# Will this change to a Trainium2 kernel pass its check?

The kernel runs 3 model parts in a row (siglip, confl, internlm) on the 8 cores of one Trainium2 chip. It is written with Tile and Bass and kept as a source tree under src/, which a build step joins into one file. The check builds it, runs it in the instruction-level simulator with the race detector on, and compares the outputs with a reference. The source before the change passes.

## The change

~~~diff
--- a/src/common/exchange.py
+++ b/src/common/exchange.py
@@ -3,7 +3,6 @@
     return nc.gpsimd.remote_dma_broadcast_einops(out, src, remote_sem=sem, local_sem=s.sent, repeat="R p f -> S p R f")
 def scatter(nc, s, out, src, sem):
     return nc.gpsimd.remote_dma_broadcast_einops(out, src, remote_sem=sem, local_sem=s.sent, rearrange="R (S i) u f -> S (R i) u f")
-def credit(nc, s, sem, *bufs):
-    i = nc.gpsimd.remote_sem_update_broadcast(sem, s.sent, release=list(bufs))
-    assert i.ins.remote_sem_inc() == ARRIVE, i.ins.remote_sem_inc()
+def prepare(nc, s):
+    nc.gpsimd.remote_sem_update_broadcast(s.hello, s.sent, release=[])
 
--- a/src/common/sems.py
+++ b/src/common/sems.py
@@ -1,12 +1,12 @@
 LOCAL = """zero up_pe up_act dn_pe dn_act dn_dve at_s at_m at_e at_r at_p at_t
-at_c at_v at_x con_pool con_dve col_act fin fin1 fin2 fin3 pw_in
+at_c at_v at_x con_pool con_dve col_dve fin fin1 fin2 fin3 pw_in
 vec_in1 vec_in2 vec_in3 qk_pe qk_dve qk_act v_pe
 v_act v_dve res_pe h1_act h1_dve vec_in cst_dve vec_pe vec_dve rot_pe rot_dve
 rot_act tab_pe tab_dve norm_in row_in glu_pe glu_act glu_dve cv_pe cv_dve cv_tr
 cv_act sent norm_in2 kt_pe kt_act il_pe il_dve il_act il_sq fold_dve il_fold
 fold_pe fold_w fold_k hand_pe y_dve""".split()
 HALVES = ["own_pe", "own_dve", "own_act", "res_in"]
-REMOTE = ["gat0", "gat1", "sct00", "sct01", "sct10", "sct11", "conv", "yout0", "yout1", "yout2", "last", "free"]
+REMOTE = ["gat0", "gat1", "sct00", "sct01", "sct10", "sct11", "conv", "yout0", "yout1", "yout2", "last", "free", "hello"]
 class Sems:
     def __init__(self, tc):
         for n in LOCAL:
--- a/src/confl/plan.py
+++ b/src/confl/plan.py
@@ -39,7 +39,7 @@
 def norm_rows(nc, s, ins, rows):
     for i, n in enumerate(NORM):
         for j in range(2):
-            nc.gpsimd.dma_start(out=rows[2 * i + j, :], in_=ins["confl_" + ("g_", "b_")[j] + n]).then_inc(s.row_in, 16)
+            nc.sync.dma_start(out=rows[2 * i + j, :], in_=ins["confl_" + ("g_", "b_")[j] + n]).then_inc(s.row_in, 16)
 def norms(nc, a, s, rows):
     nc.sync.wait_ge(s.row_in, 160)
     for g in range(4):
--- a/src/prologue.py
+++ b/src/prologue.py
@@ -1,4 +1,4 @@
-from src.common import consts, vectors
+from src.common import consts, exchange, vectors
 from src.common.exchange import ARRIVE
 from src.confl import plan as cplan
 from src.internlm import plan as iplan
@@ -11,7 +11,7 @@
     vectors.load(nc.sync, vs, a["rowS"], s.vec_in, slice(splan.FIRST))
     splan.load(nc, a, stream, ins)
     consts.make(nc, a, s)
-    qkv.clear(nc, a, s)
+    exchange.prepare(nc, s)
     cplan.vectors(vc, vt, ins)
     iplan.vectors(vc, vt, ins)
     cplan.vectors_pid(vc, ins, pid)
@@ -22,15 +22,15 @@
     nc.tensor.wait_ge(s.con_dve, 1)
     ps = a.f32(7, vs.w)
     vectors.columns(nc, a, vs, a["rowS"], ps, (s.vec_in, 16 * splan.FIRST), s.vec_pe, slice(0, 18))
-    nc.scalar.wait_ge(s.vec_pe, 1)
-    nc.scalar.copy(a["biasA"][:, :], ps[:, 0:9])
-    nc.scalar.copy(a["gainA"][:, :], ps[:, 9:18]).then_inc(s.col_act, 1)
+    nc.vector.wait_ge(s.vec_pe, 1)
+    nc.vector.tensor_copy(a["biasA"][:, :], ps[:, 0:9])
+    nc.vector.tensor_copy(a["gainA"][:, :], ps[:, 9:18]).then_inc(s.col_dve, 1)
     return pid
 def weights(nc, a, s, stream, ins, rows):
-    splan.load_rows(nc, a, s, stream, ins)
     cplan.norm_rows(nc, s, ins, rows)
     nc.sync.wait_ge(s.gat[1], ARRIVE)
     splan.load_rest(nc, a, s, stream, ins)
+    splan.load_rows(nc, a, s, stream, ins)
     cplan.load(nc, a, stream, ins)
     cplan.norms(nc, a, s, rows)
 def later(nc, a, s, stream, ins):
@@ -64,7 +64,7 @@
     iplan.values(nc, a, stream, ins, 6, 8)
 def columns(nc, a, s, vs, vt, vc):
     ps = a.f32(7, vs.w)
-    nc.tensor.wait_ge(s.col_act, 1)
+    nc.tensor.wait_ge(s.col_dve, 1)
     vectors.columns(nc, a, vs, a["rowS"], ps, (s.vec_in1, 16 * (len(vs.loads) - splan.FIRST)), s.vec_pe, slice(18, None))
     vectors.keep(nc, ps, a["vecS"][:, 0 : vs.w], (s.vec_pe, 2), s.vec_dve)
     for i, (vec, row, sem, out) in enumerate(((vt, "rowT", s.vec_in3, "taps"), (vc, "rowC", s.vec_in2, "vecC"))):
--- a/src/schedule.py
+++ b/src/schedule.py
@@ -175,7 +175,7 @@
         nc.scalar.wait_ge(s.yout2, 16 * 4)
         nc.scalar.wait_ge(s.il_dve, 13)
         nc.scalar.nop().then_inc(s.fin3, 1)
-        nc.gpsimd.wait_ge(s.sent, 16 * (24 + 14 + 16 + 4 + 4))
+        nc.gpsimd.wait_ge(s.sent, 16 * (1 + 24 + 14 + 16 + 4 + 4))
         nc.gpsimd.wait_ge(s.last, 16 * 4)
         nc.gpsimd.nop().then_inc(s.fin2, 1)
     for i in (0, 2, 1):
--- a/src/siglip/plan.py
+++ b/src/siglip/plan.py
@@ -15,13 +15,13 @@
 def load(nc, a, stream, ins):
     g = lambda n: ins[f"siglip_{n}"]
     for i, n in enumerate(("w_q", "w_k", "w_v")):
-        stream.load(nc.sync, WQ + i, a["sw_qkv"][:, i, :, :], rows(g(n), 9))
+        stream.load(nc.scalar, WQ + i, a["sw_qkv"][:, i, :, :], rows(g(n), 9))
 def load_rows(nc, a, s, stream, ins):
     g = lambda n: ins[f"siglip_{n}"]
     for i, n in ((BO, "b_o"), (BD, "b_down")):
         stream.load(nc.sync, i, a["brow"][:, i - BO, :], g(n).rearrange("(g w) -> g w", g=4))
     for i, n in enumerate(("g_m", "b_m")):
-        spread(nc.gpsimd, a["normS"][:, i, :], g(n), s.norm_in)
+        spread(nc.sync, a["normS"][:, i, :], g(n), s.norm_in)
 def load_rest(nc, a, s, stream, ins):
     g = lambda n: ins[f"siglip_{n}"]
     put = lambda i, out, in_: stream.load(nc.sync, i, out, in_)
--- a/src/siglip/qkv.py
+++ b/src/siglip/qkv.py
@@ -7,14 +7,13 @@
 ACT = mybir.ActivationFunctionType
 BANKS = (4, 7, 5, 6)
 def clear(nc, a, s):
-    nc.gpsimd.wait_ge(s.con_pool, 1)
     for n in ("sw_o", "qT", "kT", "mixT"):
         x = nc.gpsimd.memset(a[n][64:128, :, :], 0.0)
     x.then_inc(s.zero, 1)
 FOLD = 3
 def fold(nc, a, s, stream, part):
     t, w, ps, bias = nc.tensor, a["sw_qkv"], a.f32(FOLD, 6), a["biasA"]
-    t.wait_ge(s.col_act, 1)
+    t.wait_ge(s.col_dve, 1)
     t.wait_ge(*stream.at(plan.WQ + part))
     for hd in range(HEADS):
         out = ps[0:DH, 2 * part + hd : 2 * part + hd + 1]
@@ -22,12 +21,11 @@
             x = t.matmul(out, w[:, part, c, hd * DH : hd * DH + DH], bias[:, c : c + 1], start=c == 0, stop=c == K - 1, skip_group_check=True)
     part == 2 and x.then_inc(s.fold_pe, 1)
 def scale(nc, a, s, stream, i):
-    nc.vector.wait_ge(s.col_act, 1)
     nc.vector.wait_ge(*stream.at(plan.WQ + i))
     gain = a["gainA"][:, :].unsqueeze(2).broadcast_to([128, K, QKV])
     nc.vector.tensor_tensor(a["sg_qkv"][:, i, :, :], a["sw_qkv"][:, i, :, :], gain, ALU.mult).then_inc(s.fold_w, 1)
 def scale_k(nc, a, s, stream):
-    nc.scalar.wait_ge(s.col_act, 1)
+    nc.scalar.wait_ge(s.col_dve, 1)
     nc.scalar.wait_ge(*stream.at(plan.WK))
     for c in range(K):
         x = nc.scalar.activation(a["sg_qkv"][:, 1, c, :], a["sw_qkv"][:, 1, c, :], ACT.Copy, scale=a["gainA"][:, c : c + 1])
--- a/src/siglip/start.py
+++ b/src/siglip/start.py
@@ -11,6 +11,7 @@
         entry.settle(nc, a, s, h)
         own.launch(nc, a, s, h, -1, W, h == 0)
         qkv.scale(nc, a, s, stream, 2 * h)
+    qkv.clear(nc, a, s)
     qkv.scale_k(nc, a, s, stream)
     for part in range(3):
         qkv.fold(nc, a, s, stream, part)
~~~

## Review

The diff removes the function credit in src/common/exchange.py, adds prepare with a hello semaphore, drops a pool wait on con_pool, renames col_act to col_dve and moves DMA queues. This look follows those names from the diff: which lines in src/ still use credit, col_act, free, hello, con_pool, zero, sent, norm_in and row_in?

~~~text
$ grep -rnE 'credit|col_act|s\.free|hello|con_pool|s\.zero|s\.sent|norm_in\b|row_in|remote_sem|trigger|prepare' src
src/prologue.py:27:    nc.scalar.copy(a["gainA"][:, :], ps[:, 9:18]).then_inc(s.col_act, 1)
src/prologue.py:67:    nc.tensor.wait_ge(s.col_act, 1)
src/schedule.py:178:        nc.gpsimd.wait_ge(s.sent, 16 * (24 + 14 + 16 + 4 + 4))
src/internlm/mix.py:34:    sem, rounds = ((s.sct[1][0], 7), (s.sct[1][1], 7), (s.conv, 2), (s.free, 1))[n]
src/common/outputs.py:6:        nc.gpsimd.remote_dma_broadcast_einops(out, part, remote_sem=sem, local_sem=s.sent, repeat="R u i w -> S R u i w")
src/common/outputs.py:9:    nc.gpsimd.remote_dma_broadcast_einops(every, part, remote_sem=sem, local_sem=s.sent, repeat="R q i w -> S (R i) q w")
src/common/consts.py:9:    p.affine_select(ident[:, :], ident[:, :], [[-1, 128]], ALU.is_equal, 0.0, base=0, channel_multiplier=1).then_inc(s.con_pool, 1)
src/common/consts.py:12:    v.wait_ge(s.con_pool, 1)
src/common/exchange.py:3:    return nc.gpsimd.remote_dma_broadcast_einops(out, src, remote_sem=sem, local_sem=s.sent, repeat="R p f -> S p R f")
src/common/exchange.py:5:    return nc.gpsimd.remote_dma_broadcast_einops(out, src, remote_sem=sem, local_sem=s.sent, rearrange="R (S i) u f -> S (R i) u f")
src/common/exchange.py:6:def credit(nc, s, sem, *bufs):
src/common/exchange.py:7:    i = nc.gpsimd.remote_sem_update_broadcast(sem, s.sent, release=list(bufs))
src/common/exchange.py:8:    assert i.ins.remote_sem_inc() == ARRIVE, i.ins.remote_sem_inc()
src/common/sems.py:2:at_c at_v at_x con_pool con_dve col_act fin fin1 fin2 fin3 pw_in
src/common/sems.py:5:rot_act tab_pe tab_dve norm_in row_in glu_pe glu_act glu_dve cv_pe cv_dve cv_tr
src/confl/plan.py:42:            nc.gpsimd.dma_start(out=rows[2 * i + j, :], in_=ins["confl_" + ("g_", "b_")[j] + n]).then_inc(s.row_in, 16)
src/confl/plan.py:44:    nc.sync.wait_ge(s.row_in, 160)
src/siglip/attn.py:13:    nc.vector.wait_ge(s.norm_in, 128)
src/siglip/plan.py:24:        spread(nc.gpsimd, a["normS"][:, i, :], g(n), s.norm_in)
src/siglip/plan.py:31:    nc.sync.wait_ge(s.zero, 1)
src/siglip/qkv.py:10:    nc.gpsimd.wait_ge(s.con_pool, 1)
src/siglip/qkv.py:13:    x.then_inc(s.zero, 1)
src/siglip/qkv.py:17:    t.wait_ge(s.col_act, 1)
src/siglip/qkv.py:25:    nc.vector.wait_ge(s.col_act, 1)
src/siglip/qkv.py:30:    nc.scalar.wait_ge(s.col_act, 1)
src/siglip/qkv.py:53:        eng.wait_ge(s.zero, 1)
~~~

The first grep showed no caller of credit besides its definition at exchange.py:6-8, no wait on hello, and one wait on s.sent at schedule.py:178; s.free is used by mix.py:34. The diff adds hello to REMOTE in sems.py. How does sems.py allocate LOCAL and REMOTE semaphores, and does each remote name need a wait?

~~~text
$ cat -n src/common/sems.py | sed -n '1,60p'
1	LOCAL = """zero up_pe up_act dn_pe dn_act dn_dve at_s at_m at_e at_r at_p at_t
2	at_c at_v at_x con_pool con_dve col_act fin fin1 fin2 fin3 pw_in
3	vec_in1 vec_in2 vec_in3 qk_pe qk_dve qk_act v_pe
4	v_act v_dve res_pe h1_act h1_dve vec_in cst_dve vec_pe vec_dve rot_pe rot_dve
5	rot_act tab_pe tab_dve norm_in row_in glu_pe glu_act glu_dve cv_pe cv_dve cv_tr
6	cv_act sent norm_in2 kt_pe kt_act il_pe il_dve il_act il_sq fold_dve il_fold
7	fold_pe fold_w fold_k hand_pe y_dve""".split()
8	HALVES = ["own_pe", "own_dve", "own_act", "res_in"]
9	REMOTE = ["gat0", "gat1", "sct00", "sct01", "sct10", "sct11", "conv", "yout0", "yout1", "yout2", "last", "free"]
10	class Sems:
11	    def __init__(self, tc):
12	        for n in LOCAL:
13	            setattr(self, n, tc.alloc_semaphore(n))
14	        for n in HALVES:
15	            setattr(self, n, [tc.alloc_semaphore(f"{n}{h}") for h in range(2)])
16	        for n in REMOTE:
17	            setattr(self, n, tc.alloc_semaphore(n, fresh=True))
18	        self.gat, self.sct = (self.gat0, self.gat1), ((self.sct00, self.sct01), (self.sct10, self.sct11))
~~~

sems.py:16-17 allocates REMOTE names with fresh=True, and sems.py:12-13 allocates LOCAL ones without it; the file shows no wait requirement. The new hello is therefore a fresh semaphore, and remote_sem_update_broadcast is the new use of s.sent. Where does the library define alloc_semaphore with fresh, and remote_sem_update_broadcast?

~~~text
$ grep -rnE 'fresh|remote_sem_update_broadcast|remote_sem_inc|def alloc_semaphore' lib/concourse
(library or docs, not printed)
~~~

The diff raises the total wait on s.sent at schedule.py:178 and the grep showed that line as the wait in src/. That wait must be weighed against hello, which has none. What ends the kernel on the pool engine?

~~~text
$ cat -n src/schedule.py | sed -n '120,185p'
120	    up2(1, 0, {3: lambda: got(1, 5, 0.5, True)})
121	    def last_norm():
122	        own.average(nc, a, s, 1, 5)
123	        chain.final(nc, a, s, 1, 5)
124	        spread.square(nc, a, s)
125	    def last_spread():
126	        spread.average(nc, a, s, 13)
127	        spread.normalize(nc, a, s)
128	    rest = []
129	    down2(1, 0, {0: last_norm, 2: last_spread}, rest)
130	    spread.launch(nc, a, s)
131	    nc.gpsimd.wait_ge(s.gat[1], 112)
132	    for send in rest:
133	        send()
134	    key(7)
135	    warm(nc, a, 20, 0)
136	def tail(nc, a, s, full):
137	    outputs.send(nc, s, full[2], a["y1_1"][:, :], 0, s.yout1)
138	    table(nc, a, ACT.Exp, 5)
139	    iqkv.project(nc, a, s, 7)
140	    iqkv.rotate(nc, a, s)
141	    scores.cached(nc, a, s, lambda: (own.seed(nc, a, s, 0, 5, 256), own.total(nc, a, s, 0, 5, 256)))
142	    scores.softmax(nc, a, s, lambda: own.add(nc, a, s, 0, 5, 256, 0.5))
143	    own.rows(nc, a, s, 0, own.place(a, 0, 5, 256))
144	    nc.sync.wait_ge(s.yout0, 16 * 8)
145	    nc.sync.wait_ge(s.il_pe, 8)
146	    nc.sync.nop().then_inc(s.fin, 1)
147	    nc.scalar.wait_ge(s.yout1, 16 * 4)
148	    nc.scalar.nop().then_inc(s.fin1, 1)
149	    own.average(nc, a, s, 0, 5)
150	    chain.final(nc, a, s, 0, 5)
151	def run(tc, ins, outs):
152	    nc = tc.nc
153	    ins = {n: t[(slice(None),) * len(t.shape)] for n, t in ins.items()}
154	    a = Arena(nc, plan.SLAB)
155	    for table in plan.tables():
156	        a.place(table)
157	    s, stream = Sems(tc), Stream(tc)
158	    vs, vc, vt = vectors.Vectors(), vectors.Vectors(), vectors.Vectors()
159	    rows = (outs[0], outs[1][0:256, :], outs[1][256:512, :])
160	    full = [nc.dram_tensor(f"full{i}", list(o.shape), BF) for i, o in enumerate(rows)]
161	    norms = nc.dram_tensor("norms", [10, 1024], BF)
162	    done = {(s.fin, 1): [full[0][:, :]], (s.fin1, 1): [full[2][:, :]], (s.fin3, 1): [full[1][:, :]], (s.fin2, 1): a.listed(None, range(8)) + [norms[:, :]]}
163	    with tc.tile_critical(name="layers", done=done):
164	        pid = prologue.first(nc, a, s, stream, ins, vs, vc, vt)
165	        start.run(nc, a, s, stream, a["vecS"][:, vs.col["b_q"] :], lambda: prologue.columns(nc, a, s, vs, vt, vc))
166	        prologue.weights(nc, a, s, stream, ins, norms[:, :])
167	        prologue.later(nc, a, s, stream, ins)
168	        blocks(nc, a, s, stream, ins, pid, vs, vc, vt, full)
169	        tail(nc, a, s, full)
170	        mix.values(nc, a, s, stream)
171	        mix.project(nc, a, s, stream)
172	        nc.gpsimd.wait_ge(s.y_dve, 4)
173	        outputs.send(nc, s, full[1], a["y1_0"][:, :], 0, s.yout2)
174	        mix.collect(nc, a, s)
175	        nc.scalar.wait_ge(s.yout2, 16 * 4)
176	        nc.scalar.wait_ge(s.il_dve, 13)
177	        nc.scalar.nop().then_inc(s.fin3, 1)
178	        nc.gpsimd.wait_ge(s.sent, 16 * (24 + 14 + 16 + 4 + 4))
179	        nc.gpsimd.wait_ge(s.last, 16 * 4)
180	        nc.gpsimd.nop().then_inc(s.fin2, 1)
181	    for i in (0, 2, 1):
182	        outputs.store(nc.sync, rows[i], full[i])
183	    nc.sync.dma_start(out=outs[2][:, :], in_=a["y2all"][:, :, :].rearrange("p q w -> p (q w)"))
~~~

schedule.py:178-180 waits for s.sent and s.last before fin2 and shows no wait on hello; the library search named tile_rust.pyi:734-748 for fresh semaphores and bass.py:789-790 for the broadcast. Peers' increments of hello with no waiter could meet a clear at the end. What do the docs say of unwaited remote increments?

~~~text
$ grep -rnE '(no|never|without|not|un-?)\S* ?(a |any )?wait\S*.*(remote|peer|semaphore)|remote.*(never|no|unwaited|un-waited|not) .*wait|(peer|remote).*(clear|drain|exit|close).*sem|sem.*(clear|reset).*(remote|peer)|remote_sem_update_broadcast' docs
(library or docs, not printed)
~~~

The docs search did not settle unwaited remote increments; one of its hits, 02-tile.md:86, touches a critical section's unfinished DMAs. The text around 02-tile.md:86 likely states the rule for semaphores at the end of a kernel. What does that page demand of hello, which the diff leaves without a wait?

~~~text
$ cat -n docs/trainium-docs/programming-models/02-tile.md | sed -n '74,100p'
(library or docs, not printed)
~~~

02-tile.md:85-87 states no demand that each remote increment be waited for. The earlier library search named tile_rust.pyi:734-748 for the fresh id that hello takes. What does that stub promise about clearing fresh semaphores?

~~~text
$ cat -n lib/concourse/tile_rust.pyi | sed -n '715,760p'
(library or docs, not printed)
~~~

By tile_rust.pyi:735-747 the close of the context clears a semaphore of the kernel's own protocol, unless free_semaphores did so earlier in a critical section; fresh picks an id that no clear has touched while the context was open. Peers' hello increments may thus race the closing clear (hazard A); a wrong local count at schedule.py:178 could hang (hazard B). Where does the library define the broadcast's local increment and the detector's rule on clears?

~~~text
$ grep -rnE 'def remote_sem_update_broadcast|(clear|cleared|clears).*(race|unordered|not ordered|happens)|(race|unordered|not ordered).*(clear|cleared|clears)\b' lib/concourse
(library or docs, not printed)
~~~

The search gave no detector text but pointed to bass_core_rust.pyi:332 for the broadcast and to rdh_allgather.py:444, whose comment warns that an exit clear can race a send still in flight. Hazards A and B rest on the broadcast. By how much does it raise the local s.sent and remote hello?

~~~text
$ cat -n lib/concourse/bass_core_rust.pyi | sed -n '318,385p'
(library or docs, not printed)
~~~

bass_core_rust.pyi:332-349 lists the arguments and gives no increment, so hazard B stays open for now. Hazard C: the diff moves loads to nc.scalar in siglip/plan.py and the load_rows call behind load_rest in prologue.py, so a shared stream count could be met by other loads. How does Stream map an index to a semaphore, and where are the tiles of the moved accesses used?

~~~text
$ grep -rnE 'class Stream|def at\(|def load\(|self\.(sem|sems|n|count|seen|ids)\b|alloc_semaphore|"(sw_o|qT|kT|mixT|brow|normS|gainA|biasA)"|clear\(' src
src/prologue.py:14:    qkv.clear(nc, a, s)
src/prologue.py:26:    nc.scalar.copy(a["biasA"][:, :], ps[:, 0:9])
src/prologue.py:27:    nc.scalar.copy(a["gainA"][:, :], ps[:, 9:18]).then_inc(s.col_act, 1)
src/schedule.py:43:    cqkv.clear(nc, a, s)
src/common/stream.py:2:class Stream:
src/common/stream.py:4:        self.ring, self.place = [tc.alloc_semaphore(f"load{i}") for i in range(RING)], {}
src/common/stream.py:5:    def at(self, key):
src/common/stream.py:8:    def load(self, eng, key, out, in_):
src/common/plan.py:17:    yield chain(2176, 11072, ("biasA", BF, 128, 9), ("gainA", F, 128, 9), ("vecS", F, 128, 64),
src/common/plan.py:18:                ("vecC", F, 128, 64), ("taps", F, 128, 17), ("brow", BF, 4, 8, 288), ("qkvb", F, 128, 6))
src/common/plan.py:32:    yield chain(55296, 67776, ("qT", BF, 128, 2, 512), ("kT", BF, 128, 2, 512), ("V", BF, 128, 4, 144), ("P", BF, 128, 3, 512),
src/common/plan.py:33:                ("PT", BF, 128, 2, 512), ("mixT", BF, 128, 2, 512), ("sm", F, 128, 4, 4))
src/common/plan.py:44:    yield chain(86272, 94464, ("normS", BF, 128, 2, 288), ("normL", BF, 128, 10, 256))
src/common/plan.py:45:    yield chain(94880, 128480, ("sw_qkv", BF, 128, 3, 9, 144), ("sw_o", BF, 128, 2, 1152), ("sw_up", BF, 128, 9, 538), ("sw_down", BF, 128, 5, 1152))
src/common/vectors.py:3:        self.n, self.w, self.col, self.loads, self.cuts = 0, 0, {}, [], []
src/common/vectors.py:7:        self.loads.append((self.n, n, ap))
src/common/vectors.py:11:                self.cuts += [(self.w, self.n + b * m + c, m // k, k, p) for p in starts]
src/common/vectors.py:13:        self.n += n
src/common/vectors.py:14:def load(eng, vec, row, sem, part=slice(None)):
src/common/own.py:22:    t.matmul(ps, ones(a, h, k)[1][:, :], a["brow"][:, BIAS[k], 0:W], start=not direct, stop=False, skip_group_check=True)
src/common/sems.py:13:            setattr(self, n, tc.alloc_semaphore(n))
src/common/sems.py:15:            setattr(self, n, [tc.alloc_semaphore(f"{n}{h}") for h in range(2)])
src/common/sems.py:17:            setattr(self, n, tc.alloc_semaphore(n, fresh=True))
src/confl/attn.py:8:    q = lambda hd, t: a["qT"][:, hd, t * 128 : t * 128 + 128]
src/confl/attn.py:9:    k = lambda hd: a["kT"][:, 0, :]
src/confl/attn.py:11:    mix = lambda hd, h: a["mixT"][rows(hd), 0, h * 256 : h * 256 + 256]
src/confl/attn.py:21:    lhs = lambda m, u: a["mixT"][:, 0, h * 256 + u * 128 : h * 256 + u * 128 + 128]
src/confl/plan.py:19:def load(nc, a, stream, ins):
src/confl/plan.py:22:    row = lambda n: put(ROW[n][0], a["brow"][:, ROW[n][1], 0:256], g(n).rearrange("(g w) -> g w", g=4))
src/confl/conv.py:62:            nc.scalar.activation(a["mixT"][:, 0, h * 256 : h * 256 + 256], a.b16(5 + h, 256), ACT.Silu, bias=vec("b_dw"), scale=vec("g_dw")).then_inc(s.cv_act, 1)
src/confl/conv.py:64:    lhs = lambda m, u: a["mixT"][:, 0, h * 256 + u * 128 : h * 256 + u * 128 + 128]
src/confl/qkv.py:38:def clear(nc, a, s):
src/confl/qkv.py:40:    nc.vector.memset(a["qT"][64:128, 0, :], 0.0)
src/confl/qkv.py:41:    nc.vector.memset(a["qT"][0:64, 1, :], 0.0)
src/confl/qkv.py:45:        raw, dst = ((a["qraw"], a["qT"]), (a["kraw"], a["kT"]))[i]
src/build.py:158:def load(name):
src/siglip/chain.py:9:    own.normalize(nc, a, s, h, 0, W, EPS, a["normS"][:, 0, :], a["normS"][:, 1, :])
src/siglip/attn.py:5:    q = lambda hd, t: a["qT"][:, hd, t * 128 : t * 128 + 128]
src/siglip/attn.py:6:    k = lambda hd: a["kT"][:, hd, :]
src/siglip/attn.py:8:    mix = lambda hd, h: a["mixT"][0:DH, hd, h * 256 : h * 256 + 256]
(54 lines in all)
~~~

The grep placed Stream at src/common/stream.py:2-8: it keeps a ring of load semaphores, so hazard C depends on ring size and reuse. At common/plan.py:32-45 qT, kT, mixT, normS and sw_o sit in different byte ranges. Does a load check the earlier load on its ring semaphore, or does queue order alone keep the two apart?

~~~text
$ cat -n src/common/stream.py | sed -n '1,30p'
1	RING = 16
2	class Stream:
3	    def __init__(self, tc):
4	        self.ring, self.place = [tc.alloc_semaphore(f"load{i}") for i in range(RING)], {}
5	    def at(self, key):
6	        i = self.place[key]
7	        return self.ring[i % RING], 16 * (i // RING + 1)
8	    def load(self, eng, key, out, in_):
9	        assert key not in self.place, key
10	        i = self.place[key] = len(self.place)
11	        if i >= RING:
12	            eng.wait_ge(self.ring[i % RING], 16 * (i // RING))
13	        eng.dma_start(out=out, in_=in_).then_inc(self.ring[i % RING], 16)
~~~

stream.py:8-13 answers hazard C: each load takes the ring slot of its index modulo 16, and a load from index 16 on waits for the earlier one on that slot, so moving engines or order mixes no counts. Hazard D: the diff moves qkv.clear behind the launches in siglip/start.py, and zero gates sync and qkv.py:53. What surrounds it there?

~~~text
$ cat -n src/siglip/start.py | sed -n '1,40p'
1	from src.common import own
2	from src.common.warm import warm
3	from src.siglip import entry, qkv
4	from src.siglip.config import W
5	def run(nc, a, s, stream, cols, finish):
6	    for h in range(2):
7	        entry.statistics(nc, a, s, h)
8	    for h in range(2):
9	        own.average(nc, a, s, h, -1)
10	    for h in range(2):
11	        entry.settle(nc, a, s, h)
12	        own.launch(nc, a, s, h, -1, W, h == 0)
13	        qkv.scale(nc, a, s, stream, 2 * h)
14	    qkv.scale_k(nc, a, s, stream)
15	    for part in range(3):
16	        qkv.fold(nc, a, s, stream, part)
17	    finish()
18	    entry.residual(nc, a)
19	    qkv.biases(nc, a, s, cols)
20	    warm(nc, a, 4, 2)
21	    for h in range(2):
22	        qkv.keys(nc, a, s, h)
23	        qkv.order(nc, a, s, h)
24	    qkv.keep(nc, a, s)
25	    qkv.values(nc, a, s)
~~~

start.py:5-25 puts the new clear after both launches, before scale_k and the first wait on zero in trace order; the pool instructions inside own.launch were not read, so hazard D stays partly open. Hazards A and B stay open in the detector's text and the local increment. Does the check report peers' unwaited hello increments as racing the closing clear?

## Verdict

1. The change removes the unused credit, adds a broadcast on hello (prepare), moves DMA queues, moves qkv.clear behind the launches and moves the gain copies to the vector engine.
2. Stream counts: stream.py:8-13 gives each load a ring slot and makes a reusing load wait for the slot's earlier load, so mixed engines and new order do not mix counts. Hazard C is closed.
3. norm_in is waited at 128 in siglip/attn.py:13 and row_in at 160 in confl/plan.py:44; the moved DMAs keep those semaphores. The sync wait on gat[1] now precedes load_rows; a cycle there was not excluded by lines read.
4. zero: start.py:12-16 puts the memset after the launches. plan.py:32-45 gives the ranges of qT, kT, mixT and sw_o; other tables on those bytes and the pool work in own.launch were not read. Hazard D stays open, but lighter.
5. schedule.py:178 grows by 16 for the new send; the local increment of the broadcast was not found. Hazard B stays open; the increment is likely 16.
6. hello is allocated with fresh at sems.py:16-17. By tile_rust.pyi:735-747 the close of the context clears such a semaphore, unless free_semaphores did so earlier in a critical section. The grep over src/ before the change showed no hello, and the diff adds no wait on it. schedule.py:178-180 waits for the core's own sends and for s.last, neither of which observes a peer's hello. The arrival is therefore likely unordered with the closing clear. This weighs most: semaphore race.

Forecast: semaphore race.

## The check

~~~text
tile_stack_siglip_confl_internlm.py: 41 modules, 1490 lines
E   concourse.bass_interp.WorkerRaceCondition: Worker process crashed during simulation: 2 (exit code 1), 3 (exit code 1), 5 (exit code 1), 6 (exit code 1), 7 (exit code 1)
E   Worker 2 raised bass_rust.SemaphoreRace: Pool (I-3868) clears semaphore 189:hello from 16 to 0 but is not ordered after these increments of it, which may then land after it:
E     core 1 (I-239) (incremented it to 2)
E     core 0 (I-239) (incremented it to 4)
E     core 4 (I-239) (incremented it to 6)
E     core 2 (I-239) (incremented it to 8)
E     core 3 (I-239) (incremented it to 10)
E     core 7 (I-239) (incremented it to 12)
E     core 5 (I-239) (incremented it to 14)
E     core 6 (I-239) (incremented it to 16)
E   (The other workers' errors are in this exception's `raised`, and on stderr.)
1 failed
~~~

## Finding the cause

The output answers hazard A: the Pool clear of semaphore 189 hello, from 16 to 0, is not ordered after the eight cores' increments. The crashed list names workers 2, 3, 5, 6 and 7. This look follows that list into check.log: do the other workers raise the same hello message, or a second error?

~~~text
$ grep -rnE 'raised|clears semaphore|SemaphoreRace|RaceCondition|Deadlock|waiting for Sem|uninitialized|potentially' check.log
29:bass_rust.SemaphoreRace: Pool (I-3868) clears semaphore 189:hello from 16 to 0 but is not ordered after these increments of it, which may then land after it:
51:bass_rust.SemaphoreRace: Pool (I-3868) clears semaphore 189:hello from 16 to 0 but is not ordered after these increments of it, which may then land after it:
73:bass_rust.SemaphoreRace: Pool (I-3868) clears semaphore 189:hello from 16 to 0 but is not ordered after these increments of it, which may then land after it:
95:bass_rust.SemaphoreRace: Pool (I-3868) clears semaphore 189:hello from 16 to 0 but is not ordered after these increments of it, which may then land after it:
117:bass_rust.SemaphoreRace: Pool (I-3868) clears semaphore 189:hello from 16 to 0 but is not ordered after these increments of it, which may then land after it:
139:E   concourse.bass_interp.WorkerRaceCondition: Worker process crashed during simulation: 2 (exit code 1), 3 (exit code 1), 5 (exit code 1), 6 (exit code 1), 7 (exit code 1)
140:E   Worker 2 raised bass_rust.SemaphoreRace: Pool (I-3868) clears semaphore 189:hello from 16 to 0 but is not ordered after these increments of it, which may then land after it:
149:E   (The other workers' errors are in this exception's `raised`, and on stderr.)
~~~

The race named hello as the semaphore with increments that the closing Pool clear may precede. One cure is a wait that observes all arrivals at the value the message printed. This look follows the name hello and the constant ARRIVE from the diff: where do they stand in the changed source, and is ARRIVE imported in schedule.py?

~~~text
$ grep -rnE 'hello|ARRIVE|s\.last' src
src/prologue.py:2:from src.common.exchange import ARRIVE
src/prologue.py:31:    nc.sync.wait_ge(s.gat[1], ARRIVE)
src/prologue.py:37:    wait = lambda sem, n: nc.sync.wait_ge(sem, ARRIVE * n)
src/schedule.py:179:        nc.gpsimd.wait_ge(s.last, 16 * 4)
src/internlm/mix.py:2:from src.common.exchange import ARRIVE
src/internlm/mix.py:35:    return sem, ARRIVE * rounds
src/internlm/mix.py:50:        outputs.send_blocks(nc, s, a["y2all"][:, 2 * g : 2 * g + 2, :], y2[rows, :], s.last)
src/internlm/qkv.py:3:from src.common.exchange import ARRIVE
src/internlm/qkv.py:25:    t.wait_ge(s.gat[1], ARRIVE * arrived)
src/common/mlp.py:3:from src.common.exchange import ARRIVE
src/common/mlp.py:7:    t.wait_ge(s.gat[h], ARRIVE * arrived)
src/common/own.py:3:from src.common.exchange import ARRIVE
src/common/own.py:26:        t.wait_ge(s.sct[h][u], ARRIVE * (k + 1))
src/common/own.py:75:        nc.gpsimd.wait_ge(s.gat[h], ARRIVE * (k + 2))
src/common/exchange.py:1:ARRIVE = 16
src/common/exchange.py:7:    nc.gpsimd.remote_sem_update_broadcast(s.hello, s.sent, release=[])
src/common/sems.py:9:REMOTE = ["gat0", "gat1", "sct00", "sct01", "sct10", "sct11", "conv", "yout0", "yout1", "yout2", "last", "free", "hello"]
src/confl/conv.py:3:from src.common.exchange import ARRIVE
src/confl/conv.py:14:    t.wait_ge(s.gat[h], ARRIVE * arrived)
src/confl/conv.py:45:    v.wait_ge(s.conv, ARRIVE)
src/confl/qkv.py:3:from src.common.exchange import ARRIVE
src/confl/qkv.py:13:    t.wait_ge(s.gat[h], ARRIVE * arrived)
src/siglip/qkv.py:3:from src.common.exchange import ARRIVE
src/siglip/qkv.py:38:    t.wait_ge(s.gat[h], ARRIVE)
src/siglip/qkv.py:66:    eng.wait_ge(s.gat[h], ARRIVE)
~~~

check.log repeats the same hello message at lines 29, 51, 73, 95 and 117, and its printed matches contain no second kind of error. The second grep shows hello at exchange.py:7 and sems.py:9 with no wait in src/, ARRIVE as 16 at exchange.py:1, and the pool's wait on s.last at schedule.py:179. Does one more pool wait order the clear after the increments?

The message names the Pool instruction I-3868, which clears semaphore hello from 16 to 0 and is not ordered after the increments by the eight cores, two each, eight times two making 16. The diff's prepare in exchange.py:7 broadcasts hello and the diff adds it to REMOTE in sems.py:9, but the grep over src/ shows no wait on it. The pool's last waits, on s.sent and on s.last at schedule.py:179, see the core's own sends and the arrivals of the last outputs, and neither sees a peer's hello arrive. When the context closes, the clear of hello may therefore come before a late increment. The line that set it off is the remote_sem_update_broadcast on s.hello in prepare.

~~~diff
--- a/src/schedule.py
+++ b/src/schedule.py
@@ -176,6 +176,7 @@
         nc.scalar.wait_ge(s.il_dve, 13)
         nc.scalar.nop().then_inc(s.fin3, 1)
         nc.gpsimd.wait_ge(s.sent, 16 * (1 + 24 + 14 + 16 + 4 + 4))
+        nc.gpsimd.wait_ge(s.hello, 16)
         nc.gpsimd.wait_ge(s.last, 16 * 4)
         nc.gpsimd.nop().then_inc(s.fin2, 1)
     for i in (0, 2, 1):
~~~

The check likely passes: the pool waits until hello stands at 16, the total the message printed, before its closing clear, so all eight cores' increments come first. The wait sits at the end of the critical section and likely delays nothing. A further hidden race would show as a different message.

~~~text
tile_stack_siglip_confl_internlm.py: 41 modules, 1491 lines
Relative error of output 0 in the simulator: 3.646e-03
Relative error of output 1 in the simulator: 4.963e-03
Relative error of output 2 in the simulator: 6.477e-03
1 passed
~~~

## Why

The change adds a broadcast on the semaphore hello in src/common/exchange.py and lists hello in REMOTE in src/common/sems.py, but no line of the changed source waited on it. At the end, Pool waited for s.sent and s.last in src/schedule.py, and the run reported a SemaphoreRace: Pool's clear of hello from 16 to 0 was not ordered after the increments from cores 0 to 7, two each. Adding one line, a Pool wait for hello at 16 before the wait on s.last, made the check pass with the rest of the change kept, which isolates the missing wait. To carry away: the source without hello passed, hello cleared by Pool with no wait for its increments failed, and hello held once Pool waited for all 16 before the clear.

Read before the verdict: src/common/sems.py:1-60, src/schedule.py:120-185, docs/trainium-docs/programming-models/02-tile.md:74-100, lib/concourse/tile_rust.pyi:715-760, lib/concourse/bass_core_rust.pyi:318-385, src/common/stream.py:1-30, src/siglip/start.py:1-40.
